# Will this change to a Trainium2 kernel pass its check?

The kernel runs 3 model parts in a row (aimv2, helium, llama1b) on the 8 cores of one Trainium2 chip. It is written with Tile and Bass and kept as a source tree under src/, which a build step joins into one file. The check builds it, runs it in the instruction-level simulator with the race detector on, and compares the outputs with a reference. The source before the change passes.

## The change

~~~diff
--- a/src/common/stream.py
+++ b/src/common/stream.py
@@ -3,17 +3,21 @@
     def __init__(self, tc):
         self.tc, self.nc = tc, tc.nc
         self.ring = [tc.alloc_semaphore(f"load{i}") for i in range(RING)]
+        self.total = [0] * RING
         self.next = 0
-    def load(self, name, loads, queue="sync", after=()):
+    def load(self, name, loads, queue="sync", after=(), window=0):
         done, count, engine = {}, {}, getattr(self.nc, queue)
         with self.tc.tile_critical(name=name, done=done):
             if after:
                 engine.keepalive_nop([engine.lower_ap(t[:]) for t in after])
                 done[self.ring[self.next % RING], 16] = [t[:] for t in after]
             for tensor, dst, src in loads:
-                i = self.next % RING
+                i, behind = self.next % RING, (self.next - window) % RING
+                if window:
+                    engine.wait_ge(self.ring[behind], count.get(behind, self.total[behind]))
                 self.next += 1
                 count[i] = count.get(i, 0) + 16
+                self.total[i] += 16
                 engine.dma_start(dst, src).then_inc(self.ring[i], 16)
                 done.setdefault((self.ring[i], count[i]), []).append(tensor[:])
 
--- a/src/helium/loads.py
+++ b/src/helium/loads.py
@@ -1,16 +1,19 @@
 from src.common.types import P
 from src.helium.config import HEADS
+WINDOW = 3
 def load_front(k, b, half, after):
     ins, loads = k.ins, []
     w, first = ((b.wqkv, 0), (b.wtwin, 1024))[half]
     for c, n, name in ((0, HEADS * P, "helium_w_q"), (HEADS * P, P, "helium_w_k"), (HEADS * P + P, P, "helium_w_v")):
         src = ins[name][first : first + 1024, :].rearrange("(k p) c -> p k c", p=P)
-        loads.append((w, w[:, :, c : c + n], src))
+        step = 4 if n > P else 8
+        loads += [(w, w[:, i : i + step, c : c + n], src[:, i : i + step, :]) for i in range(0, 8, step)]
     if half:
         for raw, name in ((b.cosn, "helium_cos"), (b.sinn, "helium_sin")):
             loads.append((raw, raw[:], ins[name][:, :].rearrange("(t p) c -> p t c", p=P)))
-    k.stream.load("load_helium", loads, after=after)
+    k.stream.load("load_helium", loads, after=after, window=WINDOW if after else 0)
 def load_back(k, b, after):
     src = k.ins["helium_w_o"][:, :].rearrange("(k p) c -> p k c", p=P)
-    k.stream.load("load_helium_o", [(b.wo, b.wo[:, i : i + 8, :], src[:, i : i + 8, :]) for i in (0, 8)], after=after)
+    k.stream.load("load_helium_o", [(b.wo, b.wo[:, i : i + 4, :], src[:, i : i + 4, :]) for i in range(0, 16, 4)],
+                  after=after, window=WINDOW)
 
--- a/src/helium/qkv.py
+++ b/src/helium/qkv.py
@@ -5,19 +5,24 @@
 N = HEADS + 1
 def heads(ap):
     return ap[:, 0 : N * P].rearrange("p (h c) -> p h c", h=N)
-def products(k, a, b, t):
+def products(k, a, b, t, part):
     nc, number = k.nc, RAW[t % 2]
     received, z = z_tile(a, t)
     raw = k.bank[number]
-    k.take(k.pe, number)
-    k.pe.wait(*(b.at.get(("added", j)) for j in range(KT)))
-    for h in range(N):
+    if part == 0:
+        k.take(k.pe, number)
+        k.pe.wait(*(b.at.get(("added", j)) for j in range(KT)))
+    for h in (range(HEADS), range(HEADS, N))[part]:
         inst = matmul.accumulate(nc, raw[:, h * P : (h + 1) * P], [(b.wqkv[:, j, h * P : (h + 1) * P], z[:, j, :]) for j in range(KT)])
-    b.at["valued", t] = n = k.pe.add(matmul.accumulate(nc, raw[:, N * P :], [(z[:, j, :], b.wqkv[:, j, N * P :]) for j in range(KT)]))
+    if part:
+        inst = matmul.accumulate(nc, raw[:, N * P :], [(z[:, j, :], b.wqkv[:, j, N * P :]) for j in range(KT)])
+    b.at["multiplied", t] = k.pe.add(inst)
     k.pe.over(received, b.wqkv, raw)
+def rounded(k, b, t):
+    raw = k.bank[RAW[t % 2]]
     k.take(k.act, ("qkb", t % 2))
-    k.act.wait(n)
-    b.at["rounded", t] = k.act.add(nc.scalar.copy(b.qkb[t % 2][:], raw[:, 0 : N * P]))
+    k.act.wait(b.at["multiplied", t])
+    b.at["rounded", t] = k.act.add(k.nc.scalar.copy(b.qkb[t % 2][:], raw[:, 0 : N * P]))
     k.act.over(raw, b.qkb[t % 2])
 def swap(k, b, t):
     number = SWAPPED[t % 2]
@@ -28,7 +33,7 @@
     k.pe.over(b.qkb[t % 2], k.bank[number])
 def values(k, b, t):
     raw = k.bank[RAW[t % 2]]
-    k.act.wait(b.at["valued", t], b.at["rooted", t])
+    k.act.wait(b.at["multiplied", t], b.at["rooted", t])
     b.at["scaled", t] = k.act.add(k.nc.scalar.activation(b.v[:, t, :], raw[:, N * P :], ACT.Copy, scale=b.r[t][:]))
     k.act.over(raw, b.v, b.r[t])
 def rotate(k, b, t):
--- a/src/llama1b/loads.py
+++ b/src/llama1b/loads.py
@@ -1,19 +1,25 @@
 from src.common.types import P
 from src.llama1b.config import FIRST, HEAD, HEADS, KT, SEQS
+WINDOW = 3
 def load_cache(k, c, which, after):
     tensor, name = {"k": (c.kc, "llama1b_k_past"), "v": (c.vc, "llama1b_v_past")}[which]
     src = k.ins[name][:, 0, :, :].rearrange("b (p t) e -> p b t e", p=P)
-    k.stream.load("load_cache", [(tensor, tensor[:, b : b + 4], src[:, b : b + 4]) for b in range(0, SEQS, 4)], after=after)
+    k.stream.load("load_cache", [(tensor, tensor[:, b : b + 4], src[:, b : b + 4]) for b in range(0, SEQS, 4)],
+                  after=after, window=WINDOW)
 def load_front(k, c, after):
     ins, loads = k.ins, []
     for first, n, name in ((0, HEADS * HEAD, "q"), (HEADS * HEAD, HEAD, "k"), ((HEADS + 1) * HEAD, HEAD, "v")):
         src = ins[f"llama1b_w_{name}"][:, :].rearrange("(k p) c -> p k c", p=P)
-        for w, tiles in ((c.wqkv[0], slice(0, FIRST)), (c.wqkv[1], slice(FIRST, KT))):
-            loads.append((w, w[:, :, first : first + n], src[:, tiles, :]))
+        for w, at, end in ((c.wqkv[0], 0, FIRST), (c.wqkv[1], FIRST, KT)):
+            step = 5 if n > HEAD else KT
+            for i in range(at, end, step):
+                tiles = slice(i, min(i + step, end))
+                loads.append((w, w[:, tiles.start - at : tiles.stop - at, first : first + n], src[:, tiles, :]))
     for raw, name in ((c.cosn, "cos"), (c.sinn, "sin")):
         loads.append((raw, raw[:], ins[f"llama1b_{name}"][0:1, :].to_broadcast([SEQS, 32])))
-    k.stream.load("load_llama1b", loads, after=after)
+    k.stream.load("load_llama1b", loads, after=after, window=WINDOW)
 def load_back(k, c, after):
     src = k.ins["llama1b_w_o"][:, :].rearrange("(k p) c -> p k c", p=P)
-    k.stream.load("load_llama1b_o", [(c.wo, c.wo[:, i : i + 8, :], src[:, i : i + 8, :]) for i in (0, 8)], after=after)
+    k.stream.load("load_llama1b_o", [(c.wo, c.wo[:, i : i + 4, :], src[:, i : i + 4, :]) for i in range(0, 16, 4)],
+                  after=after, window=WINDOW)
 
--- a/src/llama1b/qkv.py
+++ b/src/llama1b/qkv.py
@@ -8,7 +8,7 @@
     for i, sign in enumerate((-1.0, 1.0)):
         pool.add(g.tensor_copy(c.cosf[:, i, :], c.cosn[:]))
         pool.add(g.tensor_scalar(c.sinf[:, i, :], c.sinn[:], sign, None, ALU.mult))
-    pool.add(g.memset(c.spread[:], 0.0))
+    k.give(pool.add(g.memset(c.spread[:], 0.0)), "llama tables")
     pool.over(c.cosn, c.sinn, c.cosf, c.sinf, c.spread)
 def products(k, c):
     nc, bank = k.nc, k.bank[BANK]
@@ -25,6 +25,7 @@
     cos = c.cosf[:].unsqueeze(1).to_broadcast([SEQS, N, 2, 32])
     turnA, turnB = (x[:].rearrange("b h (s e) -> b h s e", s=2) for x in (c.turnA, c.turnB))
     dve.wait(c.at["raw"])
+    k.take(dve, "llama tables")
     dve.add(nc.vector.tensor_tensor(turnA, heads, cos, ALU.mult))
     for s in range(2):
         sin = c.sinf[:, s, :].unsqueeze(1).to_broadcast([SEQS, N, 32])
--- a/src/llama1b/scores.py
+++ b/src/llama1b/scores.py
@@ -15,6 +15,7 @@
     n = pe.add(inst)
     pe.over(c.turned)
     act.wait(n)
+    k.take(act, "llama tables")
     matrix = c.spread[:].rearrange("p (j c) -> p j c", j=PAIRS)
     for s in range(2):
         rows = slice(s * HEAD, (s + 1) * HEAD)
--- a/src/schedule.py
+++ b/src/schedule.py
@@ -65,6 +65,8 @@
         CUT,
         (consts.rest,),
         CUT,
+        (gains.turn, 7, 2),
+        CUT,
     ]
 def aimv2(k, a, b, c):
     t1, t2, t3, t0 = 1, 2, 3, 0
@@ -77,18 +79,19 @@
         on_dve(t1), (m, a, t1), (m_send, a, t1), (w, a, t2), (warm, 6, 1), on_act(t2), (e, a, t0), (m, a, t2), (m_send, a, t2),
         (w, a, t3), (warm, 5, 2), on_dve(t3), (m, a, t3), (m_send, a, t3), (w, a, t0), (warm, 6, 1), on_act(t0),
         (o, a, t1), (o_send, a, t1), (m, a, t0), (m_send, a, t0), (warm, 4, 1), (o, a, t2), (o_send, a, t2),
-        (warm, 4, 4), (sq, a, t1, k.dve), (u, a, t1, 0), (u, a, t1, 1), (sums, a, t1), (sq, a, t2, k.dve), (roots, a, t1),
-        (o, a, t3), (o_send, a, t3), (o, a, t0), (o_send, a, t0), (act, a, t1),
-        (h_loads.load_front, b, 1, [a.x1s[t0]]), (h_loads.load_back, b, []),
-        (u, a, t2, 0), (sums, a, t2), (roots, a, t2), (turn, a, t1), (u, a, t2, 1), (act, a, t2), (sq, a, t3, k.act), (down, a, t1), (a_down.send, a, t1),
-        (u, a, t3, 0), (sums, a, t3), (roots, a, t3), (turn, a, t2), (u, a, t3, 1), (act, a, t3), (sq, a, t0, k.act), (down, a, t2), (a_down.send, a, t2),
-        CUT, (gains.turn, 1, 2), CUT,
+        (h_loads.load_front, b, 1, [a.x1s[t2]]),
+        (o, a, t3), (o_send, a, t3), (warm, 4, 4),
+        (sq, a, t1, k.dve), (u, a, t1, 0), (o, a, t0), (o_send, a, t0), (u, a, t1, 1), (sums, a, t1),
+        (sq, a, t2, k.dve), (roots, a, t1), (act, a, t1), (h_loads.load_back, b, []),
+        (u, a, t2, 0), (sums, a, t2), (roots, a, t2), (turn, a, t1), (u, a, t2, 1), (act, a, t2), (down, a, t1), (a_down.send, a, t1),
+        (sq, a, t3, k.dve), (h_weights.add_up, b, range(2)),
+        (u, a, t3, 0), (sums, a, t3), (roots, a, t3), (turn, a, t2), (u, a, t3, 1), (act, a, t3), (down, a, t2), (a_down.send, a, t2),
+        (h_weights.add_up, b, range(2, 4)),
         (a_fold.run, a, t1), (a_fold.send, a, t1), (a_fold.rows, a, t1),
-        (l_loads.load_cache, c, "k", [a.ys[t1]]),
+        (h_weights.add_up, b, range(4, 8)), (l_loads.load_cache, c, "k", [a.ys[t1]]),
         (turn, a, t3), (down, a, t3), (a_down.send, a, t3),
-        (h_weights.add_up, b, range(4)),
+        (sq, a, t0, k.act), (h_weights.angles, b),
         (a_fold.run, a, t2), (a_fold.send, a, t2), (a_fold.rows, a, t2),
-        (h_weights.add_up, b, range(4, 8)), (h_weights.angles, b),
         (l_loads.load_front, c, [a.ys[t2]]),
     ]
 def helium(k, a, b, c):
@@ -98,31 +101,31 @@
         return [(h_qkv.swap, b, t), (h_norm.tables, b, t), (h_qkv.values, b, t), (h_qkv.rotate, b, t), (h_project.own_columns, a, b, t)]
     def mix(t):
         return [(h_att.mix, b, t, 0), (h_att.mix, b, t, 1), (h_att.send, b, t)]
-    def norm(t):
-        return [(h_norm.squares, a, b, t), (h_norm.sums, b, t), (h_norm.roots, b, t)]
-    scores, weights, mixed = h_att.scores, h_att.weights, h_att.mix
+    def front(t):
+        return [(h_norm.squares, a, b, t), (h_qkv.products, a, b, t, 0), (h_norm.sums, b, t), (h_norm.roots, b, t),
+                (h_qkv.products, a, b, t, 1), (h_qkv.rounded, b, t)]
+    scores, weights = h_att.scores, h_att.weights
     keys = l_cache.steps(k, c)
     return [
-        (h_qkv.products, a, b, 0), *norm(0),
-        (sums, a, t0), (roots, a, t0), (u, a, t0, 0), *rotate(0), (u, a, t0, 1), (act, a, t0),
-        (a_fold.run, a, t3), (a_fold.send, a, t3),
-        (l_loads.load_cache, c, "v", [b.qkT]), (l_loads.load_back, c, []),
-        (scores, b, 0, 0), (scores, b, 0, 1), (weights, b, 0, 0), (weights, b, 0, 1), (turn, a, t0), *mix(0),
-        (a_fold.rows, a, t3), (down, a, t0), (a_down.send, a, t0),
-        (h_qkv.products, a, b, 1), *norm(1),
+        *front(0), *rotate(0),
+        (sums, a, t0), (roots, a, t0), (u, a, t0, 0), (scores, b, 0, 0), (scores, b, 0, 1), (weights, b, 0, 0), (weights, b, 0, 1),
+        *mix(0), (u, a, t0, 1), (act, a, t0),
+        (a_fold.run, a, t3), (a_fold.send, a, t3), (a_fold.rows, a, t3),
+        (l_loads.load_cache, c, "v", [b.mixs[0]]), (l_loads.load_back, c, []),
+        *front(1), (turn, a, t0), (down, a, t0), (a_down.send, a, t0),
         (h_project.run, b, 0), (l_enter.pick, b, c), (l_enter.send, c),
-        (l_qkv.tables, c), *rotate(1), *keys[:2],
+        *rotate(1), *keys[:2], (scores, b, 1, 0), (scores, b, 1, 1), (warm, 3, 2),
         (l_enter.gain, c), (l_enter.sums, c), (l_enter.roots, c), (l_qkv.products, c),
-        (scores, b, 1, 0), (scores, b, 1, 1), (weights, b, 1, 0), (l_qkv.rotate, c), *keys[2:],
-        (l_scores.spread, c), (weights, b, 1, 1), (l_scores.scores, c), *mix(1),
-        (h_qkv.products, a, b, 2), (l_scores.weights, c), *norm(2), (l_mix.turn, c), (l_mix.values, c), (l_mix.lift, c), (l_mix.send, c),
-        *rotate(2),
+        (weights, b, 1, 0), (weights, b, 1, 1), (l_qkv.tables, c), (l_qkv.rotate, c), *mix(1), *keys[2:],
+        (l_scores.spread, c), (l_scores.scores, c),
+        *front(2), (l_scores.weights, c), *rotate(2), (l_mix.turn, c), (l_mix.values, c), (l_mix.lift, c), (l_mix.send, c),
+        (scores, b, 2, 0), (scores, b, 2, 1), (weights, b, 2, 0), (weights, b, 2, 1), *mix(2),
         (h_project.run, b, 1), (h_project.send_all, b, 1),
-        (scores, b, 2, 0), (scores, b, 2, 1), (weights, b, 2, 0), (weights, b, 2, 1),
-        (l_project.run, b, c), (l_project.send, c), *mix(2),
-        (a_fold.run, a, t0), (a_fold.rows, a, t0), (a_fold.send_rows, a, 1, 2, 3, 0), (h_project.send, b, 0),
+        (l_project.run, b, c), (l_project.send, c),
+        (a_fold.run, a, t0), (a_fold.rows, a, t0),
         (h_project.run, b, 2), (h_project.send_all, b, 2),
+        (a_fold.send_rows, a, 1, 2, 3, 0), (h_project.send, b, 0),
+        (l_project.store, c), (h_project.store_all, b, 1), (h_project.store_all, b, 2),
         (a_fold.store, a, 1, 2, 3, 0), (h_project.store, b, 0),
-        (l_project.store, c), (h_project.store_all, b, 1), (h_project.store_all, b, 2),
     ]
 
~~~

## Review

The change alters the load windows, the split of the helium products and the order in schedule.py. Which steps does src/schedule.py list in enter and at the start of aimv2 before the change, and in what order?

~~~text
$ cat -n src/schedule.py | sed -n '1,80p'
1	from contextlib import ExitStack
2	from src.aimv2 import attention as a_att
3	from src.aimv2 import fold as a_fold
4	from src.aimv2 import loads as a_loads
5	from src.aimv2 import mlp_down as a_down
6	from src.aimv2 import mlp_up as a_up
7	from src.aimv2 import norm as a_norm
8	from src.aimv2 import plan as a_plan
9	from src.aimv2 import project as a_project
10	from src.aimv2 import qkv as a_qkv
11	from src.common import arena, consts, exchange, gains
12	from src.common.core import Core
13	from src.common.play import CUT, play
14	from src.common.warm import warm
15	from src.helium import attention as h_att
16	from src.helium import loads as h_loads
17	from src.helium import norm as h_norm
18	from src.helium import plan as h_plan
19	from src.helium import project as h_project
20	from src.helium import qkv as h_qkv
21	from src.helium import weights as h_weights
22	from src.llama1b import cache as l_cache
23	from src.llama1b import enter as l_enter
24	from src.llama1b import loads as l_loads
25	from src.llama1b import mix as l_mix
26	from src.llama1b import plan as l_plan
27	from src.llama1b import project as l_project
28	from src.llama1b import qkv as l_qkv
29	from src.llama1b import scores as l_scores
30	def run(tc, ins, outs):
31	    with ExitStack() as stack:
32	        k = Core(tc, ins, outs, stack)
33	        k.pid = k.nc.gpsimd.partition_id()
34	        a = a_plan.Plan(k.arena)
35	        b = h_plan.Plan(k.arena, a.receive_end)
36	        c = l_plan.Plan(k.arena, b.work_end, b.receive_end)
37	        k.gains = gains.Gains(k.arena, k.consts.end, arena.CONSTS_END)
38	        k.own_slot = (k.nc.vector.partition_id() % 4) * 2
39	        with exchange.opened(tc, a.received + b.received + c.received, 32) as k.exchange, tc.manual_schedule():
40	            play(k, "enter", enter(k, a, b))
41	            play(k, "aimv2", aimv2(k, a, b, c))
42	            play(k, "helium", helium(k, a, b, c))
43	def enter(k, a, b):
44	    act, dve = k.act, k.dve
45	    return [
46	        (a_loads.load_entry, a),
47	        (consts.first,),
48	        CUT,
49	        (warm, 7, 16),
50	        (a_norm.squares, a, 0, act), (a_norm.squares, a, 1, dve), (a_norm.squares, a, 2, act), (a_norm.squares, a, 3, act),
51	        (a_norm.roots, a, 0, (0,)), (a_norm.scale, a, 0),
52	        (a_norm.turn, a, 0), (a_norm.copy, a, 0, dve), (warm, 7, 1), (a_norm.turn, a, 1), (a_norm.copy, a, 1, act),
53	        CUT,
54	        (warm, 7, 2), (gains.turn, 7, 1),
55	        CUT,
56	        (a_norm.roots, a, 2, (2, 3)), (a_norm.scale, a, 2), (a_qkv.gains, a, dve, range(2)),
57	        (warm, 7, 2), (a_norm.turn, a, 2), (a_norm.copy, a, 2, act), (a_norm.turn, a, 3), (a_norm.copy, a, 3, dve),
58	        (a_loads.load_rest, a),
59	        (h_loads.load_front, b, 0, []),
60	        (a_qkv.gains, a, act, range(2, 4)), (a_qkv.gains, a, dve, range(4, 8)),
61	        (a_qkv.products, a),
62	        (a_up.gains, a, dve, a.wg, range(8)), (a_up.gains, a, act, a.wu, range(4)),
63	        (a_up.gains, a, act, a.wu, (6, 7)), (a_up.gains, a, dve, a.wu, (4, 5)),
64	        (a_qkv.copies, a),
65	        CUT,
66	        (consts.rest,),
67	        CUT,
68	    ]
69	def aimv2(k, a, b, c):
70	    t1, t2, t3, t0 = 1, 2, 3, 0
71	    s, e, w, m, m_send = a_att.scores, a_att.exponents, a_att.weights, a_att.mix, a_att.send
72	    on_dve, on_act = (lambda t: (a_att.copy, a, t, k.dve)), (lambda t: (a_att.copy, a, t, k.act))
73	    o, o_send = a_project.run, a_project.send
74	    u, sums, roots, act, turn, down, sq = a_up.products, a_up.sums, a_up.roots, a_up.activate, a_up.turn, a_down.run, a_up.squares
75	    return [
76	        (s, a, t1), (s, a, t2), (s, a, t3), (s, a, t0), (e, a, t1), (e, a, t2), (warm, 4, 2), (w, a, t1), (e, a, t3), (warm, 5, 2),
77	        on_dve(t1), (m, a, t1), (m_send, a, t1), (w, a, t2), (warm, 6, 1), on_act(t2), (e, a, t0), (m, a, t2), (m_send, a, t2),
78	        (w, a, t3), (warm, 5, 2), on_dve(t3), (m, a, t3), (m_send, a, t3), (w, a, t0), (warm, 6, 1), on_act(t0),
79	        (o, a, t1), (o_send, a, t1), (m, a, t0), (m_send, a, t0), (warm, 4, 1), (o, a, t2), (o_send, a, t2),
80	        (warm, 4, 4), (sq, a, t1, k.dve), (u, a, t1, 0), (u, a, t1, 1), (sums, a, t1), (sq, a, t2, k.dve), (roots, a, t1),
~~~

The lines gave enter and the start of aimv2, and the import of Core from src/common/core.py. Where are bank, take and give set up in it?

~~~text
$ cat -n src/common/core.py | sed -n '1,28p'
1	from src.common.arena import Arena
2	from src.common.consts import Consts
3	from src.common.lanes import Lanes
4	from src.common.stream import Stream
5	class Core(Lanes):
6	    def __init__(self, tc, ins, outs, stack):
7	        super().__init__(tc)
8	        self.nc, self.ins, self.outs = tc.nc, ins, outs
9	        self.arena = Arena(tc.nc, stack)
10	        self.bank = self.arena.bank
11	        self.consts = Consts(self.arena, self.touched)
12	        self.stream = Stream(tc)
13	        self.exchange = None
14	        self.held, self.busy = {}, set()
15	    def take(self, lane, *names):
16	        self.wait_for(lane, *names)
17	        for name in names:
18	            if isinstance(name, int):
19	                assert name not in self.busy, f"bank {name} is still in use"
20	                self.busy.add(name)
21	    def wait_for(self, lane, *names):
22	        assert not self.busy & set(names), f"of banks {names} one is still in use"
23	        lane.wait(*(self.held.get(name) for name in names))
24	    def give(self, mark, *names):
25	        for name in names:
26	            self.held[name] = mark
27	            self.busy.discard(name)
28	        return mark
~~~

The imports of schedule.py also name src/common/play.py. What does a CUT do to the sections on each side of it?

~~~text
$ cat -n src/common/play.py | sed -n '1,21p'
1	CUT = "cut"
2	OUTSIDE = ("send", "store", "load")
3	def play(k, name, steps):
4	    inside, count = [], 0
5	    def flush():
6	        nonlocal count
7	        if inside:
8	            with k.section(f"{name}{count}"):
9	                for fn, *args in inside:
10	                    fn(k, *args)
11	            inside.clear()
12	            count += 1
13	    for step in steps:
14	        if step == CUT:
15	            flush()
16	        elif step[0].__name__.split("__")[-1].startswith(OUTSIDE):
17	            flush()
18	            step[0](k, *step[1:])
19	        else:
20	            inside.append(step)
21	    flush()
~~~

The change adds a window wait to src/common/stream.py. What is RING, and which engine waits and issues the loads?

~~~text
$ cat -n src/common/stream.py | sed -n '1,18p'
1	RING = 24
2	class Stream:
3	    def __init__(self, tc):
4	        self.tc, self.nc = tc, tc.nc
5	        self.ring = [tc.alloc_semaphore(f"load{i}") for i in range(RING)]
6	        self.next = 0
7	    def load(self, name, loads, queue="sync", after=()):
8	        done, count, engine = {}, {}, getattr(self.nc, queue)
9	        with self.tc.tile_critical(name=name, done=done):
10	            if after:
11	                engine.keepalive_nop([engine.lower_ap(t[:]) for t in after])
12	                done[self.ring[self.next % RING], 16] = [t[:] for t in after]
13	            for tensor, dst, src in loads:
14	                i = self.next % RING
15	                self.next += 1
16	                count[i] = count.get(i, 0) + 16
17	                engine.dma_start(dst, src).then_inc(self.ring[i], 16)
18	                done.setdefault((self.ring[i], count[i]), []).append(tensor[:])
~~~

Hazards opened: the window wait in stream.py may use cumulative totals against rebased counts (semaphore race or deadlock); load_front of helium's second half now comes earlier; "llama tables", the split products and bank holds may clash in the new order. How does Tile treat semaphore values at tile_critical boundaries?

~~~text
$ grep -rnE tile_critical docs
(library or docs, not printed)
~~~

The grep pointed to docs/trainium-docs/programming-models/02-tile.md lines 86 to 140, but showed no counting rule yet. Are wait values inside a critical section with done relative to the section's start?

~~~text
$ cat -n docs/trainium-docs/programming-models/02-tile.md | sed -n '114,193p'
(library or docs, not printed)
~~~

02-tile.md lines 149 to 180 showed that a listed semaphore is counted over the context and the entry count is added to the body's own wait_ge. It did not settle a semaphore listed in an earlier section but not in this one, as in the window waits, so that stays open. Next, do products, rounded, swap, values and rotate order qkb, raw and v in one section?

~~~text
$ cat -n src/helium/qkv.py | sed -n '1,49p'
1	from src.common import matmul
2	from src.common.types import ACT, ALU, P
3	from src.helium.config import HEADS, KT, z_tile
4	RAW, SWAPPED = (4, 6), (5, 7)
5	N = HEADS + 1
6	def heads(ap):
7	    return ap[:, 0 : N * P].rearrange("p (h c) -> p h c", h=N)
8	def products(k, a, b, t):
9	    nc, number = k.nc, RAW[t % 2]
10	    received, z = z_tile(a, t)
11	    raw = k.bank[number]
12	    k.take(k.pe, number)
13	    k.pe.wait(*(b.at.get(("added", j)) for j in range(KT)))
14	    for h in range(N):
15	        inst = matmul.accumulate(nc, raw[:, h * P : (h + 1) * P], [(b.wqkv[:, j, h * P : (h + 1) * P], z[:, j, :]) for j in range(KT)])
16	    b.at["valued", t] = n = k.pe.add(matmul.accumulate(nc, raw[:, N * P :], [(z[:, j, :], b.wqkv[:, j, N * P :]) for j in range(KT)]))
17	    k.pe.over(received, b.wqkv, raw)
18	    k.take(k.act, ("qkb", t % 2))
19	    k.act.wait(n)
20	    b.at["rounded", t] = k.act.add(nc.scalar.copy(b.qkb[t % 2][:], raw[:, 0 : N * P]))
21	    k.act.over(raw, b.qkb[t % 2])
22	def swap(k, b, t):
23	    number = SWAPPED[t % 2]
24	    k.take(k.pe, number)
25	    k.pe.wait(b.at["rounded", t])
26	    n = k.pe.add(k.nc.tensor.matmul(k.bank[number][:, 0 : N * P], k.consts.swap[:], b.qkb[t % 2][:], start=True, stop=True))
27	    b.at["swapped", t] = k.give(n, ("qkb", t % 2))
28	    k.pe.over(b.qkb[t % 2], k.bank[number])
29	def values(k, b, t):
30	    raw = k.bank[RAW[t % 2]]
31	    k.act.wait(b.at["valued", t], b.at["rooted", t])
32	    b.at["scaled", t] = k.act.add(k.nc.scalar.activation(b.v[:, t, :], raw[:, N * P :], ACT.Copy, scale=b.r[t][:]))
33	    k.act.over(raw, b.v, b.r[t])
34	def rotate(k, b, t):
35	    nc, raw, swapped = k.nc, k.bank[RAW[t % 2]], k.bank[SWAPPED[t % 2]]
36	    table = lambda i: b.table[t][:, i, :].unsqueeze(1).to_broadcast([P, N, P])
37	    k.take(k.dve, "turned")
38	    k.dve.wait(b.at["scaled", t], b.at["tabled", t])
39	    n = k.dve.add(nc.vector.tensor_tensor(b.turnA[:], heads(raw), table(0), ALU.mult))
40	    k.give(n, RAW[t % 2])
41	    k.dve.over(raw)
42	    k.dve.wait(b.at["swapped", t])
43	    n = k.dve.add(nc.vector.tensor_tensor(b.turnB[:], heads(swapped), table(1), ALU.mult))
44	    k.give(n, SWAPPED[t % 2])
45	    k.dve.over(swapped, b.table[t])
46	    k.dve.wait(n)
47	    n = k.dve.add(nc.vector.tensor_tensor(b.qkT[:, :, t * P : (t + 1) * P], b.turnA[:], b.turnB[:], ALU.add))
48	    b.at["rotated", t] = k.give(n, "turned")
49	    k.dve.over(b.qkT, b.turnA, b.turnB)
~~~

The change puts scores and weights of tile 0 in the section of rotate(0), and those of tile 2 in another section. Which banks, P and PT tiles and marks do scores, weights and mix use?

~~~text
$ cat -n src/helium/attention.py | sed -n '1,51p'
1	from src.common import matmul, softmax
2	from src.common.arena import wide
3	from src.common.types import P
4	from src.helium.config import HEADS
5	SCORES, TURN = ((4, 5), (6, 7)), (0, 1)
6	def slot(t, h):
7	    return (t * HEADS + h) % 3
8	def scores(k, b, t, h):
9	    nc, number, i, keys = k.nc, SCORES[t % 2][h], t * HEADS + h, (t + 1) * P
10	    bank, weights_, nmax = k.bank[number], b.P[slot(t, h)], b.nmax[i]
11	    k.take(k.pe, number)
12	    k.pe.wait(b.at["rotated", t])
13	    nc.tensor.matmul(bank[:, 0:keys], b.qkT[:, h, t * P : keys], b.qkT[:, HEADS, 0:keys], start=True, stop=False)
14	    n = k.pe.add(nc.tensor.matmul(bank[:, t * P : keys], k.consts.ident[:], k.consts.causal[:], start=False, stop=True))
15	    k.pe.over(b.qkT)
16	    k.dve.wait(n)
17	    n = k.dve.add(softmax.negated_max(nc, nmax[:], bank[:, 0:keys]))
18	    k.take(k.act, ("P", slot(t, h)))
19	    k.act.wait(n)
20	    b.at["powered", i] = n = k.act.add(softmax.exponents(nc, weights_[:, 0:keys], bank[:, 0:keys], nmax[:], b.rsum[i][:]))
21	    k.give(n, number)
22	    k.act.over(bank, nmax, weights_, b.rsum[i])
23	def weights(k, b, t, h):
24	    nc, number, i, keys = k.nc, TURN[h], t * HEADS + h, (t + 1) * P
25	    bank, weights_, turned = k.bank[number], b.P[slot(t, h)], b.PT[slot(t, h)]
26	    k.dve.wait(b.at["powered", i])
27	    n = softmax.divide(k, weights_[:, 0:keys], b.rsum[i][:], b.rinv[i][:])
28	    k.dve.over(b.rsum[i], b.rinv[i])
29	    k.take(k.pe, number)
30	    k.pe.wait(n)
31	    out = wide(bank)[:, 0:keys].rearrange("p (j c) -> p j c", c=P)
32	    n = k.pe.add(matmul.turn_blocks(nc, out, weights_, k.consts.ident, matmul.even_blocks(t + 1)))
33	    k.give(n, ("P", slot(t, h)))
34	    k.pe.over(weights_)
35	    k.take(k.dve, ("PT", slot(t, h)))
36	    k.dve.wait(n)
37	    b.at["copied", i] = k.give(k.dve.add(nc.vector.tensor_copy(turned[:, 0 : t + 1, :], out)), number)
38	    k.dve.over(bank, turned)
39	def mix(k, b, t, h):
40	    nc, number, i = k.nc, SCORES[t % 2][h], t * HEADS + h
41	    bank, turned = k.bank[number], b.PT[slot(t, h)]
42	    k.take(k.pe, number)
43	    k.pe.wait(b.at["copied", i], b.at["scaled", t])
44	    n = k.pe.add(matmul.accumulate(nc, bank[:, 0:P], [(b.v[:, j, :], turned[:, j, :]) for j in range(t + 1)]))
45	    k.give(n, ("PT", slot(t, h)))
46	    k.pe.over(b.v, turned)
47	    k.act.wait(n)
48	    k.give(k.act.add(nc.scalar.copy(b.mixs[t][:, h, :], bank[:, 0:P])), number)
49	    k.act.over(bank, b.mixs[t])
50	def send(k, b, t):
51	    k.exchange.gather(b.mixR[t][:], b.mixs[t][:], "R p h c -> S p R h c")
~~~

The change puts o of aimv2 batch 0 between the two u steps of batch 1, and lists sums, roots and u of batch 0 behind helium's front(0) and rotate(0). Which banks, tiles and marks does src/aimv2/mlp_up.py use?

~~~text
$ cat -n src/aimv2/mlp_up.py | sed -n '1,80p'
1	from src.aimv2.config import EPS, GAIN_M, HID, HIDDEN, KT, STAT, turn_of
2	from src.common import matmul, norms
3	from src.common.arena import wide
4	from src.common.types import ACT, ALU, P
5	GATE, UP, TURN = (4, 6), (5, 7), (0, 1)
6	def gains(k, p, lane, w, tiles):
7	    for i in tiles:
8	        g = k.consts.gains1[:, GAIN_M + i : GAIN_M + i + 1]
9	        if lane is k.act:
10	            n = lane.add(k.nc.scalar.activation(w[:, i, :], w[:, i, :], ACT.Copy, scale=g))
11	        else:
12	            n = lane.add(lane.engine.tensor_scalar(w[:, i, :], w[:, i, :], g, None, ALU.mult))
13	        p.at["gained", id(w), i] = n
14	    lane.over(w)
15	def squares(k, p, t, lane):
16	    x, sq = p.x1R[t], p.sq[t]
17	    if lane is k.act:
18	        inst = k.nc.scalar.activation(sq[:], x[:], ACT.Square)
19	    else:
20	        inst = k.nc.vector.tensor_tensor(sq[:], x[:], x[:], ALU.mult)
21	    p.at["squared", t] = lane.add(inst)
22	    lane.over(x, p.sq[t])
23	def products(k, p, t, part):
24	    nc, i = k.nc, turn_of(t) % 2
25	    gate, up = k.bank[GATE[i]], k.bank[UP[i]]
26	    if part == 0:
27	        k.take(k.pe, GATE[i], UP[i])
28	    for j in range(part * KT // 2, (part + 1) * KT // 2):
29	        one = dict(start=j == 0, stop=j == KT - 1)
30	        k.pe.wait(p.at.get(("gained", id(p.wg), j)), p.at.get(("gained", id(p.wu), j)))
31	        nc.tensor.matmul(gate[:, 0:HIDDEN], p.x1R[t][:, j, :], p.wg[:, j, :], **one)
32	        inst = nc.tensor.matmul(up[:, 0:HIDDEN], p.x1R[t][:, j, :], p.wu[:, j, :], **one)
33	    p.at["multiplied", t] = k.pe.add(inst)
34	    k.pe.over(p.x1R[t], p.wg, p.wu, gate, up)
35	def sums(k, p, t):
36	    number = TURN[turn_of(t) % 2]
37	    bank = k.bank[number]
38	    k.take(k.pe, number)
39	    k.pe.wait(p.at["squared", t])
40	    column = k.consts.stat[:, STAT : STAT + 1]
41	    p.at["summed", t] = k.pe.add(matmul.accumulate(k.nc, bank[:, 0:1], [(p.sq[t][:, j, :], column) for j in range(KT)]))
42	    k.pe.over(p.sq[t], bank)
43	def roots(k, p, t):
44	    nc, number = k.nc, TURN[turn_of(t) % 2]
45	    bank = k.bank[number]
46	    k.dve.wait(p.at["summed", t])
47	    n = k.give(k.dve.add(norms.add_eps(nc.vector, p.mean[t][:], bank[:, 0:1], 4 * EPS)), number)
48	    k.dve.over(bank)
49	    k.pool.wait(n)
50	    n = p.at["rooted", t] = k.pool.add(norms.inverse_root(k, p.rh[t][:], p.mean[t][:]))
51	    k.pool.over(p.mean[t])
52	    k.dve.wait(n)
53	    p.at["halved", t] = k.dve.add(norms.twice_square(nc, p.c[t][:], p.rh[t][:]))
54	    k.dve.over(p.rh[t], p.c[t])
55	def activate(k, p, t):
56	    nc, i = k.nc, turn_of(t) % 2
57	    gate, up = k.bank[GATE[i]], k.bank[UP[i]]
58	    k.take(k.act, ("tanh", i))
59	    k.act.wait(p.at["multiplied", t], p.at["rooted", t])
60	    n = k.act.add(nc.scalar.activation(p.tanh[i][:], gate[:, 0:HIDDEN], ACT.Tanh, scale=p.rh[t][:]))
61	    k.act.over(p.rh[t])
62	    k.take(k.dve, ("gate", i), ("hid", i))
63	    k.dve.wait(n)
64	    n = k.dve.add(nc.vector.scalar_tensor_tensor(p.gate[i][:], p.tanh[i][:], 1.0, gate[:, 0:HIDDEN], ALU.add, ALU.mult))
65	    k.give(n, GATE[i], ("tanh", i))
66	    k.dve.over(gate, p.tanh[i])
67	    k.dve.wait(n, p.at["halved", t])
68	    n = k.dve.add(nc.vector.scalar_tensor_tensor(p.hid[i][:], up[:, 0:HIDDEN], p.c[t][:], p.gate[i][:], ALU.mult, ALU.mult))
69	    p.at["hidden", t] = k.give(n, UP[i], ("gate", i))
70	    k.dve.over(up, p.gate[i], p.c[t], p.hid[i])
71	def turn(k, p, t):
72	    nc, i = k.nc, turn_of(t) % 2
73	    bank = k.bank[TURN[i]]
74	    out = wide(bank)[:, 0 : 3 * P].rearrange("p (j c) -> p j c", j=3)
75	    k.take(k.pe, TURN[i])
76	    k.pe.wait(p.at["hidden", t])
77	    n = k.pe.add(matmul.turn_blocks(nc, out, p.hid[i], k.consts.ident, HID))
78	    k.give(n, ("hid", i))
79	    k.pe.over(p.hid[i])
80	    k.act.wait(n)
~~~

The change adds the hold "llama tables" around the memset of spread. Which lanes write and read cosf, sinf, raw and turned in src/llama1b/qkv.py, and which bank is BANK?

~~~text
$ cat -n src/llama1b/qkv.py | sed -n '1,36p'
1	from src.common import matmul
2	from src.common.types import ACT, ALU
3	from src.llama1b.config import COLUMNS, HEAD, HEADS, KT, SEQS
4	BANK = 3
5	N = HEADS + 1
6	def tables(k, c):
7	    g, pool = k.nc.gpsimd, k.pool
8	    for i, sign in enumerate((-1.0, 1.0)):
9	        pool.add(g.tensor_copy(c.cosf[:, i, :], c.cosn[:]))
10	        pool.add(g.tensor_scalar(c.sinf[:, i, :], c.sinn[:], sign, None, ALU.mult))
11	    pool.add(g.memset(c.spread[:], 0.0))
12	    pool.over(c.cosn, c.sinn, c.cosf, c.sinf, c.spread)
13	def products(k, c):
14	    nc, bank = k.nc, k.bank[BANK]
15	    k.take(k.pe, BANK)
16	    k.pe.wait(c.at["gained"])
17	    n = k.pe.add(matmul.accumulate(nc, bank[0:SEQS, 0:COLUMNS], [(c.xg[:, i, :], c.w_tile(i)) for i in range(KT)]))
18	    k.pe.over(c.xg, *c.wqkv)
19	    k.act.wait(n, c.at["rooted"])
20	    c.at["raw"] = k.give(k.act.add(nc.scalar.activation(c.raw[:], bank[0:SEQS, 0:COLUMNS], ACT.Copy, scale=c.r[:])), BANK)
21	    k.act.over(bank, c.r, c.raw)
22	def rotate(k, c):
23	    nc, dve = k.nc, k.dve
24	    heads = c.raw[:, 0 : N * HEAD].rearrange("b (h s e) -> b h s e", h=N, s=2)
25	    cos = c.cosf[:].unsqueeze(1).to_broadcast([SEQS, N, 2, 32])
26	    turnA, turnB = (x[:].rearrange("b h (s e) -> b h s e", s=2) for x in (c.turnA, c.turnB))
27	    dve.wait(c.at["raw"])
28	    dve.add(nc.vector.tensor_tensor(turnA, heads, cos, ALU.mult))
29	    for s in range(2):
30	        sin = c.sinf[:, s, :].unsqueeze(1).to_broadcast([SEQS, N, 32])
31	        n = dve.add(nc.vector.tensor_tensor(turnB[:, :, s, :], heads[:, :, 1 - s, :], sin, ALU.mult))
32	    c.at["vnew"] = dve.add(nc.vector.tensor_copy(c.vnew[:], c.raw[:, N * HEAD :]))
33	    dve.over(c.raw, c.cosf, c.sinf, c.vnew)
34	    dve.wait(n)
35	    c.at["rotated"] = dve.add(nc.vector.tensor_tensor(c.turned[:], c.turnA[:], c.turnB[:], ALU.add))
36	    dve.over(c.turnA, c.turnB, c.turned)
~~~

The spread tile is cleared in tables and used in src/llama1b/scores.py. Which lanes use spread, knew and the banks there, and which marks do they wait for?

~~~text
$ cat -n src/llama1b/scores.py | sed -n '1,56p'
1	from src.common import softmax
2	from src.common.arena import wide
3	from src.common.types import ACT, ALU
4	from src.llama1b.config import HEAD, HEADS, PAIRS, PAST, ROWS, SCALE, SEQS
5	TURN, PASTS, NEW = 3, 2, 3
6	def spread(k, c):
7	    nc, pe, act = k.nc, k.pe, k.act
8	    bank, ident = k.bank[TURN], k.consts.ident
9	    k.take(pe, TURN)
10	    pe.wait(c.at["rotated"])
11	    out = wide(bank)[:, 0 : (HEADS + 1) * SEQS].rearrange("p (h b) -> p h b", h=HEADS + 1)
12	    for h in range(HEADS + 1):
13	        for s in range(2):
14	            inst = nc.tensor.transpose(out[s * HEAD : (s + 1) * HEAD, h, :], c.turned[:, h, :], ident[0:SEQS, 0:SEQS])
15	    n = pe.add(inst)
16	    pe.over(c.turned)
17	    act.wait(n)
18	    matrix = c.spread[:].rearrange("p (j c) -> p j c", j=PAIRS)
19	    for s in range(2):
20	        rows = slice(s * HEAD, (s + 1) * HEAD)
21	        src = out[rows, 0:HEADS, s::2].rearrange("p h j -> p j h")
22	        act.add(nc.scalar.activation(matrix[rows, :, 4 * s : 4 * s + HEADS], src, ACT.Copy, scale=SCALE))
23	    c.at["spread"] = k.give(act.add(nc.scalar.copy(c.knew[:], out[:, HEADS, :])), TURN)
24	    act.over(bank, c.spread, c.knew)
25	def scores(k, c):
26	    nc, pe = k.nc, k.pe
27	    past, new, ident = k.bank[PASTS], k.bank[NEW], k.consts.ident
28	    k.take(pe, PASTS, NEW)
29	    pe.wait(c.at["spread"], *(c.at[x] for x in c.at if x[0] == "keys"))
30	    for j in range(PAIRS):
31	        one = dict(start=j == 0, stop=j == PAIRS - 1)
32	        inst = nc.tensor.matmul(past[0:ROWS, :], c.spread[:, j * ROWS : (j + 1) * ROWS], c.keysT[:, j, :], **one)
33	    c.at["scored"] = pe.add(inst)
34	    for j in range(PAIRS):
35	        nc.tensor.matmul(new[0:ROWS, 0:SEQS], c.spread[:, j * ROWS : (j + 1) * ROWS], c.knew[:], start=j == 0, stop=False)
36	    c.at["scored new"] = pe.add(nc.tensor.matmul(new[0:ROWS, 0:SEQS], ident[0:ROWS, 0:ROWS], k.consts.own_key[:], start=False, stop=True))
37	    pe.over(c.spread, c.knew, c.keysT, past, new)
38	def weights(k, c):
39	    nc, act, dve = k.nc, k.act, k.dve
40	    past, new = k.bank[PASTS], k.bank[NEW]
41	    dve.wait(c.at["scored"])
42	    dve.add(softmax.negated_max(nc, c.nmax[:, 0:1], past[0:ROWS, :]))
43	    dve.wait(c.at["scored new"])
44	    n = dve.add(softmax.negated_max(nc, c.nmax[:, 1:2], new[0:ROWS, 0:SEQS]))
45	    dve.wait(n)
46	    n = dve.add(nc.vector.tensor_tensor(c.nmax[:, 2:3], c.nmax[:, 0:1], c.nmax[:, 1:2], ALU.min))
47	    act.wait(n)
48	    act.add(softmax.exponents(nc, c.weights[:, 0:PAST], past[0:ROWS, :], c.nmax[:, 2:3], c.rsum[:, 0:1]))
49	    n = act.add(softmax.exponents(nc, c.weights[:, PAST:], new[0:ROWS, 0:SEQS], c.nmax[:, 2:3], c.rsum[:, 1:2]))
50	    k.give(n, PASTS, NEW)
51	    act.over(past, new, c.nmax)
52	    dve.wait(n)
53	    n = dve.add(nc.vector.tensor_tensor(c.rsum[:, 2:3], c.rsum[:, 0:1], c.rsum[:, 1:2], ALU.add))
54	    dve.wait(n)
55	    c.at["weighed"] = softmax.divide(k, c.weights[:], c.rsum[:, 2:3], c.rinv[:])
56	    dve.over(c.weights, c.rsum, c.rinv)
~~~

The files read show held marks for helium and aimv2 banks 0, 1 and 4 to 7, and the diff has "llama tables" covering cosf and sinf in one section. The cache steps are split into keys[:2] and keys[2:] by schedule.py: what banks, lanes and marks do they use?

~~~text
$ cat -n src/llama1b/cache.py | sed -n '1,22p'
1	from src.common.arena import wide
2	from src.common.types import P
3	from src.llama1b.config import HEAD, TILES
4	BANKS = (6, 7)
5	def turn(k, c, first, number, lane, copy):
6	    nc, bank = k.nc, k.bank[number]
7	    k.take(k.pe, number)
8	    out = wide(bank)[:].rearrange("p (j t c) -> p j t c", j=2, t=TILES)
9	    for j in range(2):
10	        for t in range(TILES):
11	            for s in range(2):
12	                keys = c.kc[:, 2 * (first + j) + s, t, :]
13	                inst = nc.tensor.transpose(out[s * HEAD : (s + 1) * HEAD, j, t, :], keys, k.consts.ident[:])
14	    n = k.pe.add(inst)
15	    k.pe.over(c.kc)
16	    lane.wait(n)
17	    dst = c.keysT[:, first : first + 2, :].rearrange("p j (t c) -> p j t c", t=TILES)
18	    c.at["keys", first] = k.give(lane.add(copy(dst, out)), number)
19	    lane.over(bank, c.keysT)
20	def steps(k, c):
21	    act, dve = (k.act, k.nc.scalar.copy), (k.dve, k.nc.vector.tensor_copy)
22	    return [(turn, c, 2 * i, BANKS[i % 2], *(act, dve)[i % 2]) for i in range(4)]
~~~

The lines closed the bank hazard of the keys: they take 6 and 7 after rotate(1) gives them. The entry count for window waits stays open. Does the changed kernel pass?

## Verdict

1. The change adds window waits to the load stream, splits helium products, and moves steps between sections in schedule.py.
2. Window waits (heaviest risk): 02-tile.md adds the entry count to a body's wait on a listed semaphore. stream.py uses the section's count for those and the running total for others. If Tile also shifted semaphores listed only earlier, the wait would hang. The text likely limits the shift to this section's list. This is left open and weighed as harmless.
3. Banks: helium scores of tile 0 now share the section of rotate(0). rotate gives 4 and 5 (qkv.py 40, 44), scores take them (attention.py 11) and wait for "rotated". The aimv2 roots give 1 before weights take it. Keys take 6 and 7 after rotate(1) gives them.
4. Split products: rounded and values wait for "multiplied", set by part 1; rotate waits for "scaled" before reading raw.
5. llama tables: pool gives the mark after the memset, and rotate takes it. The spread step runs in a later section, where Tile orders the tiles named in pool.over.
6. sq of batch 0 now follows load_cache "k". Its old read, sums of batch 0, also followed that load, so kc likely does not overlap it. The arena offsets were not read.
7. Earlier loads: at section edges Tile orders accesses to tensors that alloc_sbuf_tensor_at placed on shared bytes under different names (02-tile.md); handles that a kernel builds itself are excepted.

Forecast: passes.

## The check

~~~text
tile_stack_aimv2_helium_llama1b.py: 43 modules, 1503 lines
Relative error of output 0 in the simulator: 4.038e-03
Relative error of output 1 in the simulator: 6.257e-03
Relative error of output 2 in the simulator: 7.531e-03
1 passed
~~~

## What the pass rests on

The check passed with errors up to 7.531e-03, so the open window question did not fire. The choice falls on the take of "llama tables" in rotate, as the changed order puts tables behind enter.roots on Pool. Does the kernel fail without that one wait?

In the old order l_qkv.tables stood before l_enter.roots on Pool, so the chain roots, "rooted", act, "raw", dve ordered cosf and sinf transitively. The changed order puts tables after roots in the same section, so "raw" no longer covers them. The take of "llama tables" in rotate of src/llama1b/qkv.py then guards the DVE reads of cosf and sinf against the Pool writes. Without it the race detector should report them.

~~~diff
--- a/src/llama1b/qkv.py
+++ b/src/llama1b/qkv.py
@@ -25,7 +25,6 @@
     cos = c.cosf[:].unsqueeze(1).to_broadcast([SEQS, N, 2, 32])
     turnA, turnB = (x[:].rearrange("b h (s e) -> b h s e", s=2) for x in (c.turnA, c.turnB))
     dve.wait(c.at["raw"])
-    k.take(dve, "llama tables")
     dve.add(nc.vector.tensor_tensor(turnA, heads, cos, ALU.mult))
     for s in range(2):
         sin = c.sinf[:, s, :].unsqueeze(1).to_broadcast([SEQS, N, 32])
~~~

The build should succeed, and the run should end in a data race: likely a RaceCondition between the Pool writes of cosf or sinf in tables and the DVE reads in rotate of src/llama1b/qkv.py.

~~~text
tile_stack_aimv2_helium_llama1b.py: 43 modules, 1502 lines
E   concourse.bass_interp.WorkerRaceCondition: Worker process crashed during simulation: 1 (exit code 1), 2 (exit code 1), 3 (exit code 1), 5 (exit code 1), 6 (exit code 1), 7 (exit code 1), 8 (exit code 1)
E   Worker 1 raised bass_rust.RaceCondition: Single-core race (core 0)
E   READ(timed_kernel/l_cosf_296) without proper synchronization with prior op WRITE(timed_kernel/l_cosf_296) which is Pool instruction #36, but this READ is only synchronized with Pool instructions through #35.
E   Prior Instruction I-1844 :  PL TensorCopy wait:S[load21]>=32 out=[dt.float32@timed_kernel/l_cosf_296_set:[[64, 16], [1, 32]]] in=[dt.bfloat16@timed_kernel/l_cosn_294_set:[[32, 16], [1, 32]]]  update:S[pool]++1 layer=timed_kernel
E   Current Instruction I-1850 : DVE TensorTensor wait:S[DMAHOSTGEN2_88]>=48 out=[dt.float32@timed_kernel/l_turnA_302_set:[[320, 16], [1, 320]]] in=[dt.float32@timed_kernel/l_raw_301_set:[[384, 16], [1, 320]], dt.float32@timed_kernel/l_cosf_296_set:[[64, 16], [0, 5], [1, 64]]] op=AluOpType.mult  update:S[dve]++1 layer=timed_kernel
E   Prior WRITE AP: PhysicalAccessPattern(ap=[[64, 16], [1, 32]], offset=0, dtype=dt.float32, dynamic_ap_info=None, memref='timed_kernel/l_cosf_296', memsetref='timed_kernel/l_cosf_296_set', shape_register=None, bass_ap=None)
E   Current READ AP: PhysicalAccessPattern(ap=[[64, 16], [0, 5], [1, 64]], offset=0, dtype=dt.float32, dynamic_ap_info=None, memref='timed_kernel/l_cosf_296', memsetref='timed_kernel/l_cosf_296_set', shape_register=None, bass_ap=None)
E   Shadow view of prior WRITE:948
E   Shadow view of current READ:990
E   Prior Instruction Traceback:
E     File "test_sim_stack_aimv2_helium_llama1b.py", line 1161, in test_tile_stack_aimv2_helium_llama1b
E       _rtest()
E     File "test_sim_stack_aimv2_helium_llama1b.py", line 867, in test_tile_stack_aimv2_helium_llama1b
E       _ret = tile_stack_aimv2_helium_llama1b_kernel(tc, ins, outs)
E     File "src/main.py:14, in tile_stack_aimv2_helium_llama1b_kernel
E       schedule__run(tc, ins, outs)
E     File "src/schedule.py:42, in schedule__run
E       common_play__play(k, "helium", schedule__helium(k, a, b, c))
E     File "src/common/play.py:17, in common_play__play
E       flush()
E     File "src/common/play.py:10, in flush
E       fn(k, *args)
E     File "src/llama1b/qkv.py:9, in llama1b_qkv__tables
E       pool.add(g.tensor_copy(c.cosf[:, i, :], c.cosn[:]))
E   Current Instruction Traceback:
E     File "test_sim_stack_aimv2_helium_llama1b.py", line 1161, in test_tile_stack_aimv2_helium_llama1b
E       _rtest()
E     File "test_sim_stack_aimv2_helium_llama1b.py", line 867, in test_tile_stack_aimv2_helium_llama1b
E       _ret = tile_stack_aimv2_helium_llama1b_kernel(tc, ins, outs)
E     File "src/main.py:14, in tile_stack_aimv2_helium_llama1b_kernel
E       schedule__run(tc, ins, outs)
E     File "src/schedule.py:42, in schedule__run
E       common_play__play(k, "helium", schedule__helium(k, a, b, c))
E     File "src/common/play.py:17, in common_play__play
E       flush()
E     File "src/common/play.py:10, in flush
E       fn(k, *args)
E     File "src/llama1b/qkv.py:28, in llama1b_qkv__rotate
E       dve.add(nc.vector.tensor_tensor(turnA, heads, cos, common_types__ALU.mult))
E   caused by RuntimeError: in instruction I-1850: OpDebugInfo(OpDebugInfoData { op_name: None, tensorizer_id: None, filename: Some("tile_stack_aimv2_helium_llama1b.py"), lineno: Some(1290), bass_funcname: Some("llama1b_qkv__rotate"), kernel_name: Some("test_tile_stack_aimv2_helium_llama1b:timed_kernel"), 
E   (The other workers' errors are in this exception's `raised`, and on stderr.)
1 failed
~~~

## Why

In the changed src/schedule.py, l_qkv.tables follows l_enter.roots in one section, so the path from "rooted" through "raw" to the DVE no longer covers Pool's writes of cosf and sinf. The mark "llama tables", given after the memset of spread and taken in rotate of src/llama1b/qkv.py, covers them. With that take removed, the run ended in a RaceCondition: the read of l_cosf was synchronized with Pool through #35, while the write was #36. The runs do not isolate the window waits in src/common/stream.py, the split helium products or the take in src/llama1b/scores.py. In these versions, rotate's read of cosf held where its waits reached a Pool mark made after tables' writes ("rooted" before the change, "llama tables" after it), and failed where they stopped one Pool instruction short of the write.

Read before the verdict: src/schedule.py:1-80, src/common/core.py:1-28, src/common/play.py:1-21, src/common/stream.py:1-18, docs/trainium-docs/programming-models/02-tile.md:114-193, src/helium/qkv.py:1-49, src/helium/attention.py:1-51, src/aimv2/mlp_up.py:1-80, src/llama1b/qkv.py:1-36, src/llama1b/scores.py:1-56, src/llama1b/cache.py:1-22.
